# Will this change to a Trainium2 kernel pass its check?

The kernel runs 3 model parts in a row (retnet, t5enc, opt) on the 8 cores of one Trainium2 chip. It is written with Tile and Bass and kept as a source tree under src/, which a build step joins into one file. The check builds it, runs it in the instruction-level simulator with the race detector on, and compares the outputs with a reference. The source before the change passes.

## The change

~~~diff
--- a/src/common/handover.py
+++ b/src/common/handover.py
@@ -5,6 +5,7 @@
         self.arrival = None
     def give(self, block, b, c0=0, c1=OWN):
         self.arrival = block.gather((self.landing(b)[:, :, c0:c1], self.own(b)[:, c0:c1]), read=block.take())
+        return self.arrival
 class Output:
     def __init__(self, nc, ids, out):
         self.nc, self.ids, self.out = nc, ids, out
--- a/src/retnet/ffn.py
+++ b/src/retnet/ffn.py
@@ -24,17 +24,17 @@
     turn_rows(L, L.hr[b][:, 0], L.hid[b], "hidden")
 def share_hid(L, b):
     own, sibling = (rows(L.hr[b][:, slot]) for slot in range(2))
-    L.ffn_block.pair(sibling, own, L.ffn_block.take(), L.ffn_block.take())
+    L.arrival = L.ffn_block.pair(sibling, own, L.ffn_block.take(), L.ffn_block.take())
 def down_proj(L, b):
     pair = lambda k, i: (L.hr[b][:, k // NE, k % NE, :], L.wdn[k][:, :, i * P : (i + 1) * P])
     total = PartialSum(L, "d", NE, pair, "out")
     total.run()
     y = L.tile("yp", [P, PAIRS, 2, P])
     total.leave(y, L.x1[b])
-    L.ffn_block.scatter(L.parts[b], y, slice(0, 2), L.ffn_block.take(), L.ffn_block.take())
+    L.arrival = L.ffn_block.scatter(L.parts[b], y, slice(0, 2), L.ffn_block.take(), L.ffn_block.take())
 def finish(L, b):
     add_parts(L.nc, L.next.own(b), L.x1[b][:], L.parts[b])
-    L.next.give(L.rows_block, b)
+    L.arrival = L.next.give(L.rows_block, b)
 def store(L, b):
     L.output.store(b, L.next.landing(b))
 
--- a/src/retnet/outproj.py
+++ b/src/retnet/outproj.py
@@ -23,5 +23,5 @@
     if b in EARLY:
         L.mix_block.gather((L.x1r[b][:], L.x1s[b][:]))
     else:
-        L.ffn_block.gather((L.x1r[b][:], L.x1s[b][:]), read=L.ffn_block.take())
+        L.arrival = L.ffn_block.gather((L.x1r[b][:], L.x1s[b][:]), read=L.ffn_block.take())
 
--- a/src/retnet/steps.py
+++ b/src/retnet/steps.py
@@ -14,8 +14,7 @@
 qk5 gate4 M4 rope5 O0 v5 V5 X0 O1 s5 fade5 g5 G5 X1
 pv5 ln5 o2 gate5 r2 T5 close
 """
-FFN = "open_ffn m5 O3 X2 U0 X3 O4 H0 U1 X4 O5 X5 close"
-LAST = "open_rows U2 H1 D0 U3 H2 D1 F0 U4 H3 D2 F1 U5 H4 D3 F2"
+FFN = "open_ffn m5 O3 X2 U0 X3 O4 H0 U1 X4 O5 H1 X5 hold close open_rows U2"
 class RetNet(Layer):
     def __init__(self, program):
         super().__init__(program, "retnet", 0, PLACES, SETS)
@@ -56,6 +55,7 @@
     "T": attention.turn_mix, "m": attention.share_mix, "M": chain(attention.turn_mix, attention.share_mix),
     "o": outproj.project_mix, "r": outproj.residual, "O": chain(outproj.project_mix, outproj.residual),
     "X": outproj.send_x1, "U": chain(ffn.second_rms, ffn.up_proj, ffn.gelu),
+    "hold": lambda L: L.stream.hold(L.arrival),
     "H": chain(ffn.turn_hid, ffn.share_hid), "D": ffn.down_proj, "F": ffn.finish, "S": ffn.store,
 }
 
--- a/src/schedule.py
+++ b/src/schedule.py
@@ -7,9 +7,14 @@
 from src.t5enc import plan as t5enc_plan
 from src.t5enc import steps as t5enc
 RETNET_TO_T5ENC = (
-    ("t5enc", "load_bias load_up gains x0"), ("retnet", "H5 D4 F3"), ("t5enc", "x1"), ("retnet", "D5 F4"),
-    ("t5enc", "x2 kp0,0 r0 ke0,0"), ("retnet", "F5 close S0 S1 S2 S3"), ("t5enc", "q0,0 x3 k1,0 q1,0 x4 x5"),
-    ("retnet", "S4 S5"), ("t5enc", "load_gate load_out kp0,1 r1 ke0,1"),
+    ("t5enc", "wk0"), ("retnet", "D0 hold"), ("t5enc", "wk1"), ("retnet", "H2 hold"), ("t5enc", "wq0"),
+    ("retnet", "U3 D1 hold"), ("t5enc", "wq1"), ("retnet", "H3 F0 U4 D2 hold"), ("t5enc", "wv0"),
+    ("retnet", "H4 hold"), ("t5enc", "wv1"), ("retnet", "F1 U5"), ("t5enc", "gains x0"),
+    ("retnet", "H5 hold"), ("t5enc", "bias0"), ("retnet", "D3 hold"), ("t5enc", "bias1"),
+    ("retnet", "F2 D4 hold"), ("t5enc", "bias2"), ("retnet", "F3"), ("t5enc", "x1"),
+    ("retnet", "D5 hold"), ("t5enc", "bias3"), ("retnet", "F4"), ("t5enc", "x2 kp0,0 r0 ke0,0"),
+    ("retnet", "F5 hold close"), ("t5enc", "q0,0 x3 k1,0 q1,0 load_up load_out"),
+    ("retnet", "S0 S1 S2 S3"), ("t5enc", "x4 x5"), ("retnet", "S4 S5"), ("t5enc", "load_gate kp0,1 r1 ke0,1"),
 )
 keep_apart(
     retnet_plan.PLACES, "hr parts yp wdn wdn3 x1 x1_early",
@@ -26,8 +31,7 @@
     "rows xn_full w0 h m mix hid stats res1 bias mask eps bn mv rstd first_gb first_gb32 vrow vcol own_gb own_gb32")
 banks_apart(t5enc_plan.SETS, "down", opt_plan.SETS, "acc t")
 ORDER = (
-    ("retnet", "begin"), ("retnet", retnet.ATTENTION), ("t5enc", "load_kqv"), ("retnet", retnet.FFN),
-    ("t5enc", "tiles load_gains"), ("retnet", retnet.LAST),
+    ("retnet", "begin"), ("retnet", retnet.ATTENTION), ("t5enc", "tiles load_gains"), ("retnet", retnet.FFN),
     *RETNET_TO_T5ENC,
     ("t5enc", t5enc.ATTENTION), ("t5enc", t5enc.FFN),
     *T5ENC_TO_OPT,
--- a/src/t5enc/loads.py
+++ b/src/t5enc/loads.py
@@ -2,10 +2,12 @@
 from src.common.hw import CORES, KT, OWN, P
 from src.common.stream import Load
 from src.t5enc.config import FT, T, ZW
-def _projection(L, name):
-    tile = L.tile(name.replace("_", ""), [P, KT, OWN])
-    setattr(L, name.replace("_", ""), tile)
-    return Load(name, tile, tile[:], L.ins[name][:, :].rearrange("(a p) n -> p a n", p=P))
+def load_projection(L, kind, part):
+    n = KT // 2
+    tile = L.tile(f"w{kind}", [P, n, OWN], slot=part)
+    getattr(L, f"w{kind}").tiles[part * n] = tile
+    src = L.ins[f"w_{kind}"][part * n * P : (part + 1) * n * P, :].rearrange("(a p) n -> p a n", p=P)
+    L.stream.load(Load(f"w_{kind}{part}", tile, tile[:], src))
 def _bias_window(L, h):
     pb = L.ins["pos_bias"]
     window = bass.AP(tensor=pb.tensor if hasattr(pb, "tensor") else pb, offset=h * (2 * T - 1), ap=[[1, P], [1, ZW]])
@@ -16,11 +18,9 @@
     L.stream.load(
         Load("g_a", L.gv, L.gv[:], L.ins["g_a"][:].rearrange("(a n) -> a n", n=P)),
         Load("g_m", L.gv2, L.gv2[:], L.ins["g_m"][:].rearrange("(a n) -> a n", a=1)))
-def load_kqv(L):
-    L.stream.load(_projection(L, "w_k"), _projection(L, "w_q"), _projection(L, "w_v"))
-def load_bias(L):
-    L.Z = L.tiles("Z", [P, ZW])
-    L.stream.load(*(_bias_window(L, h) for h in range(4)))
+def load_bias(L, h):
+    L.Z[h] = L.tile("Z", [P, ZW], slot=h)
+    L.stream.load(_bias_window(L, h))
 def load_output_weights(L):
     L.wo = L.tile("wo", [P, KT, OWN])
     L.stream.load(Load("w_o", L.wo, L.wo[:], L.ins["w_o"][:, :].rearrange("(i p) n -> p i n", p=P)))
--- a/src/t5enc/plan.py
+++ b/src/t5enc/plan.py
@@ -20,7 +20,7 @@
         ("hidall0", ALL_HALF, FT), ("gs", 4 * HALF, 2), ("us", 4 * HALF, 2), ("ge", 4 * HALF, 2), ("hid", 2 * HALF, 4)),
     lay(R4 + 45056, ("Rh", 4 * T), ("hidall1_last", ALL_HALF)),
     lay(R5, ("wg", 2 * KT * FT * P)),
-    lay(PROJ, ("wk", 2 * KT * OWN), ("wq", 2 * KT * OWN), ("wv", 2 * KT * OWN)),
+    lay(PROJ, ("wk", KT * OWN, 2), ("wq", KT * OWN, 2), ("wv", KT * OWN, 2)),
     lay(PROJ, ("x1all1", 2 * ALL_HALF)),
     lay(R6, ("x1all0", 2 * ALL_HALF)),
     lay(R7, ("junk", ROWS)),
--- a/src/t5enc/qkv.py
+++ b/src/t5enc/qkv.py
@@ -5,7 +5,7 @@
     weights = {"k": L.wk, "q": L.wq}[which]
     cols = slice(h * HALF, (h + 1) * HALF)
     mine = slice(pair * P, (pair + 1) * P)
-    return Sum(L, which, [P, HALF], KT, lambda kt: (weights[:, kt, mine], L.xT[:, kt, cols]), "acc")
+    return Sum(L, which, [P, HALF], KT, lambda kt: (weights[kt][:, mine], L.xT[:, kt, cols]), "acc")
 def _evacuate(L, which, ps, pair, h):
     {"k": _evacuate_k, "q": _evacuate_q}[which](L, ps, pair, h)
 def project_kq(L, which, pair, h):
@@ -23,6 +23,6 @@
         out=L.qT[:, pair, h * TH : (h + 1) * TH, ::-1], in0=ps[:].rearrange("p (a b) -> p a b", b=P), scalar=0.125,
         in1=L.R[:, h * HALF : (h + 1) * HALF].rearrange("p (a b) -> p a b", b=P), op0=ALU.mult, op1=ALU.mult)
 def project_v(L, tt):
-    total = Sum(L, "v", [P, OWN], KT, lambda kt: (L.xT[:, kt, tt * P : (tt + 1) * P], L.wv[:, kt, :]), "acc")
+    total = Sum(L, "v", [P, OWN], KT, lambda kt: (L.xT[:, kt, tt * P : (tt + 1) * P], L.wv[kt]), "acc")
     return total.chunks(4, 0.52, lambda ps: times_rows(L.nc, L.v[:, tt, :], ps[:], L.rstd[:, tt : tt + 1]))
 
--- a/src/t5enc/steps.py
+++ b/src/t5enc/steps.py
@@ -2,6 +2,7 @@
 from src.common.hw import CORES, F32, OWN, P
 from src.common.program import Layer
 from src.common.steps import Fillers
+from src.common.stream import Pieces
 from src.t5enc import attention, ffn, loads, outproj, qkv, start
 from src.t5enc.config import FT, HALF, PAIRS, T, TT
 from src.t5enc.down import down, late_rows
@@ -26,7 +27,8 @@
         super().__init__(program, "t5enc", 1, PLACES, SETS)
         self.fill = Fillers()
         self.u = attention.units(self)
-        self.early, self.PT, self.y1, self.sq, self.gu = {}, {}, {}, {}, {}
+        self.wk, self.wq, self.wv = (Pieces() for _ in range(3))
+        self.early, self.Z, self.PT, self.y1, self.sq, self.gu = {}, {}, {}, {}, {}, {}
     def inlet(self):
         self.x = self.tile("x", [P, CORES, TT, OWN])
         self.xs = self.tile("xs", [P, TT, OWN])
@@ -55,8 +57,8 @@
 STEPS = {
     "open_first": open_first, "open_second": open_second, "open_hidden": open_hidden, "open_rows": open_rows,
     "close": lambda L: L.exchange.close(),
-    "tiles": start.start_tiles, "load_gains": loads.load_gains, "load_kqv": loads.load_kqv,
-    "load_bias": loads.load_bias, "load_out": loads.load_output_weights, "load_up": loads.load_up,
+    "tiles": start.start_tiles, "load_gains": loads.load_gains, "bias": loads.load_bias,
+    **{f"w{kind}": lambda L, part, kind=kind: loads.load_projection(L, kind, part) for kind in "kqv"}, "load_out": loads.load_output_weights, "load_up": loads.load_up,
     "load_gate": loads.load_gate, "load_down": loads.load_down,
     "gains": start.turn_gains, "x": start.take, "r": start.statistics,
     "k": lambda L, pair, h: now(L, qkv.project_kq(L, "k", pair, h)),
~~~

## Review

The change adds holds, splits the projection weights and reorders the handover. What do the stream's load, hold and Pieces do in src/common/stream.py, and on which queue and behind which waits do loads run?

~~~text
$ cat -n src/common/stream.py | sed -n '1,63p'
1	from contextlib import contextmanager
2	from itertools import groupby
3	from typing import NamedTuple
4	from src.common.order import after_all
5	LANES = {"bulk": 12, "paced": 3, "pool": 2}
6	LANDED = 16
7	class Load(NamedTuple):
8	    name: str
9	    tile: object
10	    out: object
11	    src: object
12	    queue: str = "sync"
13	class Pieces:
14	    def __init__(self, tiles=None):
15	        self.tiles = tiles or {}
16	    def __getitem__(self, k):
17	        first = max(n for n in self.tiles if n <= k)
18	        return self.tiles[first][:, k - first]
19	class Batch:
20	    def __init__(self, stream, lane, done):
21	        self.stream, self.lane, self.done = stream, lane, done
22	        self.counts, self.landed = {}, {}
23	    def issue(self, load):
24	        queue = getattr(self.stream.nc, load.queue)
25	        sem = self.stream.next_semaphore("pool" if load.queue == "gpsimd" else self.lane)
26	        count = self.counts.get(sem, 0)
27	        if count:
28	            queue.wait_ge(sem, count)
29	        queue.dma_start(out=load.out, in_=load.src).then_inc(sem, LANDED)
30	        self.counts[sem] = count + LANDED
31	        self.landed[load.name] = sem, self.counts[sem]
32	        self.done.setdefault(self.landed[load.name], []).extend([] if load.tile is None else [load.tile])
33	    def wait(self, engine, name):
34	        engine.wait_ge(*self.landed[name])
35	class Stream:
36	    def __init__(self, tc):
37	        self.tc, self.nc = tc, tc.nc
38	        self.rings = {lane: [tc.alloc_semaphore(f"{lane}{i}") for i in range(n)] for lane, n in LANES.items()}
39	        self.turns = dict.fromkeys(LANES, 0)
40	        self.held, self.counted = [], {}
41	    def hold(self, *instructions):
42	        self.held += instructions
43	    def next_semaphore(self, lane):
44	        ring, turn = self.rings[lane], self.turns[lane]
45	        self.turns[lane] += 1
46	        return ring[turn % len(ring)]
47	    @contextmanager
48	    def section(self, name, done=None, lane="bulk"):
49	        done = {} if done is None else done
50	        with self.tc.tile_critical(name=name, done=done) as marker:
51	            batch = Batch(self, lane, done)
52	            batch.marker = marker
53	            yield batch
54	        self.counted |= dict.fromkeys((sem.num for sem in batch.counts), marker)
55	    def load(self, *loads, lane="bulk", after=()):
56	        for _, group in groupby(loads, key=lambda one: id(one.tile)):
57	            group = list(group)
58	            with self.section(f"load_{group[0].name}", lane=lane) as batch:
59	                for one in group:
60	                    batch.issue(one)
61	            held, self.held, after = [*after, *self.held], [], ()
62	            after_all(self.tc, batch.marker, held, "held back for the exchanges beside it")
63	        return batch.marker
~~~

Stream.load runs each group in a critical section, by default on the sync queue and over the ring of 12 bulk semaphores, and hold delays just the next load's first group through after_all. The schedule also moves t5enc tiles and load_gains ahead of RetNet's FFN. What bytes do the t5enc tiles take in src/t5enc/plan.py, and which other t5enc tiles share them?

~~~text
$ cat -n src/t5enc/plan.py | sed -n '1,39p'
1	from src.common.arena import lay, plan
2	from src.common.floor import CONSTANTS, R1, R2, R3, R4, R5, R6, R7
3	from src.common.hw import CORES, D, KT, OWN, P
4	from src.t5enc.config import FT, HALF, PAIRS, T, TT, ZW
5	ALL_HALF = 2 * CORES * HALF
6	ROWS = 2 * D
7	PROJ = R5 + 20480
8	OWNED = R7 + 8256
9	PLACES = plan(
10	    lay(R1, ("x", TT * ROWS)),
11	    lay(R1, ("mixall", PAIRS * ALL_HALF, 2)),
12	    lay(R1, ("hidall1", ALL_HALF, FT - 1)),
13	    lay(R2, ("xT", 2 * KT * T)),
14	    lay(R2, ("wd", 2 * CORES * FT * OWN)),
15	    lay(R3, ("wu", 2 * KT * FT * P)),
16	    lay(R4,
17	        ("kT", 2 * PAIRS * T), ("qT", 2 * PAIRS * T), ("v", 2 * TT * OWN), ("Z", 2 * ZW, 4),
18	        ("SB", 4 * T, 3), ("P", 2 * T, 4), ("PT", 4 * TT * HALF, 2)),
19	    lay(R4,
20	        ("hidall0", ALL_HALF, FT), ("gs", 4 * HALF, 2), ("us", 4 * HALF, 2), ("ge", 4 * HALF, 2), ("hid", 2 * HALF, 4)),
21	    lay(R4 + 45056, ("Rh", 4 * T), ("hidall1_last", ALL_HALF)),
22	    lay(R5, ("wg", 2 * KT * FT * P)),
23	    lay(PROJ, ("wk", 2 * KT * OWN), ("wq", 2 * KT * OWN), ("wv", 2 * KT * OWN)),
24	    lay(PROJ, ("x1all1", 2 * ALL_HALF)),
25	    lay(R6, ("x1all0", 2 * ALL_HALF)),
26	    lay(R7, ("junk", ROWS)),
27	    lay(R7, ("wo", 2 * KT * OWN)),
28	    lay(R7 + ROWS, ("late_rows", ROWS)),
29	    lay(OWNED, ("xs", 2 * TT * OWN), ("x1res", 4 * T), ("mix", 2 * PAIRS * T), ("x1g", 4 * T), ("R", 4 * T)),
30	    lay(OWNED + 6144, ("yown", 2 * OWN, 4)),
31	    lay(OWNED + 9216, ("last_rows", ROWS // 2, 2), ("more_rows", ROWS)),
32	    lay(OWNED + 12288, ("ssall1", 4 * HALF)),
33	    lay(OWNED + 15360,
34	        ("sq", 2 * HALF, 2), ("flip", 2 * P), ("ones", 2 * P), ("gT", 4 * KT), ("gT2", 32), ("gv", 2 * P),
35	        ("gv2", 2 * OWN), ("ms", 32, 2), ("rstd", 32), ("newton", 32, 3), ("rstdh", 32), ("hi", 32, 2),
36	        ("lo", 32, 2), ("ssown", 4 * HALF), ("ssall0", 4 * HALF), ("nmax", 32, 4), ("rsum", 32, 4)),
37	    within=(0, CONSTANTS),
38	)
39	SETS = {"acc": (7, 6), "turned": (4, 5), "R": (3, 2), "down": (5, 6)}
~~~

The bytes of RetNet that stay live during the FFN are needed too. Where does src/retnet/plan.py place its tiles?

~~~text
$ cat -n src/retnet/plan.py | sed -n '1,39p'
1	from src.common.arena import lay, plan
2	from src.common.floor import CONSTANTS, R1, R3, R7
3	from src.common.hw import CORES, D, KT, OWN, P
4	from src.retnet.config import DK, DV, FIRST, H, LATER_WORDS, NB, NE, NJ, X1_WORDS
5	BLOCK_T = 2 * KT * P
6	MIX = 2 * H * NE * P
7	X1 = 2 * CORES * X1_WORDS
8	VALUES = 81920
9	TURNED = VALUES + 3 * X1
10	PROJ = TURNED + 24672
11	LATE = R7 - 5952
12	SCALARS = "bn mv ve negm rstd shift ss2 mse2 rs2".split()
13	PLACES = plan(
14	    lay(R1, ("own_rows", 1056), ("ones", 2 * P), ("ga8", 2 * OWN)),
15	    lay(R1 + 2048, ("xown", 2 * LATER_WORDS)),
16	    lay(R1 + 3 * MIX,
17	        ("xr", 3 * CORES * OWN * 2), ("cs", 2 * NB * P, 2), ("gap", 4 * NB * P), ("zero", 1024), ("squares", 1024)),
18	    lay(R1, ("mr", MIX, NB)),
19	    lay(R3, ("wo", 2 * H * NE * OWN), ("wup", 2 * CORES * NJ * DV)),
20	    lay(VALUES, ("V", 2 * DV, NB), ("qk", 8 * P, NB)),
21	    lay(VALUES, ("x1r", X1, 3)),
22	    lay(TURNED, ("xT", BLOCK_T, len(FIRST)), ("xall", 2 * CORES * LATER_WORDS)),
23	    lay(TURNED, ("wdn", BLOCK_T, 3), ("yp", 2 * D // 2, 2)),
24	    lay(TURNED + 4 * BLOCK_T + 2048, ("x1", 4 * OWN, NB - 2)),
25	    lay(PROJ,
26	        ("wq", 2 * KT * DK), ("wk", 2 * KT * DK), ("wv", 2 * KT * DV), ("wg", 2 * KT * DV),
27	        ("turn", 2 * NB * P, 2), ("rope", 8 * P, 4)),
28	    lay(PROJ, ("hr", 4 * DV, NB), ("parts", 6 * OWN, NB), ("x1r5", X1), ("hid", 2 * DV, 2)),
29	    lay(LATE,
30	        ("pT", 2 * NB * P, 2), ("mixg", 2 * DV, 2), *((name, 32, 2) for name in SCALARS),
31	        ("gaT", 64), ("own_cols", 32), ("sums", 64), ("ss", 32), ("ss_later", 32), ("mse", 32)),
32	    lay(R7, ("x1r_early", X1, 2), ("xs", 2 * NB * OWN), ("wdn3", BLOCK_T), ("x1_early", 4 * OWN, 2)),
33	    lay(R7 + 17472, ("fade", 4 * NB * P), ("sg", 2 * DV, 3)),
34	    lay(R7 + 23616,
35	        ("mixT", 2 * DV, 4), ("x1s", 2 * X1_WORDS, 3), ("x1b", 2 * OWN, 2), ("x1junk", 2 * OWN),
36	        ("rs", 32), ("rv", 32), ("leps", 32), ("mse16", 32)),
37	    within=(0, CONSTANTS),
38	)
39	SETS = {"any": tuple(range(8)), "out": (0, 1, 2, 3), "up": (4, 5), "hidden": (6, 7)}
~~~

Both plans use lay, whose rules were not in the lines read so far. How does src/common/arena.py allocate and reuse a slot, and what does keep_apart refuse?

~~~text
$ cat -n src/common/arena.py | sed -n '1,73p'
1	from math import prod
2	from typing import NamedTuple
3	import concourse.bass as bass
4	from concourse import mybir
5	from src.common.hw import BF, F32
6	SBUF_BYTES = 212832
7	BANKS, BANK_BYTES = 8, 2048
8	GRAIN = 32
9	class Place(NamedTuple):
10	    at: int
11	    size: int
12	    slots: int
13	def lay(at, *rows):
14	    places = {}
15	    for name, size, *slots in rows:
16	        size = -(-size // GRAIN) * GRAIN
17	        places[name] = Place(at, size, slots[0] if slots else 1)
18	        at += size * places[name].slots
19	    return places
20	def plan(*floors, within=(0, SBUF_BYTES)):
21	    table = {}
22	    for floor in floors:
23	        clash = table.keys() & floor.keys()
24	        assert not clash, f"placed twice: {sorted(clash)}"
25	        table |= floor
26	    for name, p in table.items():
27	        assert within[0] <= p.at and p.at + p.size * p.slots <= within[1], f"{name} is outside of {within}"
28	    return table
29	def keep_apart(held, held_names, early, early_names):
30	    for old in held_names.split():
31	        for new in early_names.split():
32	            a, b = held[old], early[new]
33	            apart = a.at + a.size * a.slots <= b.at or b.at + b.size * b.slots <= a.at
34	            assert apart, f"{new} is filled while {old} is held"
35	def banks_apart(held, held_sets, early, early_sets):
36	    taken = {bank for name in held_sets.split() for bank in held[name]}
37	    for name in early_sets.split():
38	        assert not taken & {*early[name]}, f"{name} shares banks with {held_sets}"
39	class Arena:
40	    def __init__(self, tc, stack):
41	        self.sbuf = stack.enter_context(tc.tile_pool(name="arena", bufs=1))
42	        self.psum = stack.enter_context(tc.tile_pool(name="banks", bufs=1, space=bass.MemoryType.PSUM))
43	        self.serial = 0
44	    def label(self, name):
45	        self.serial += 1
46	        return f"{name}_{self.serial}"
47	    def window(self, places, sets=None):
48	        return Window(self, places, sets or {})
49	class Window:
50	    def __init__(self, arena, places, sets):
51	        self.arena, self.places, self.sets = arena, places, sets
52	        self.turns = dict.fromkeys([*places, *sets], 0)
53	    def tile(self, name, shape, dtype=BF, slot=None, skip=0):
54	        place = self.places[name]
55	        size = prod(shape[1:]) * mybir.dt.size(dtype) + skip
56	        assert size <= place.size, f"{name}: {size} bytes do not fit in {place.size}"
57	        if slot is None:
58	            slot = self.turns[name] % place.slots
59	            self.turns[name] += 1
60	        assert 0 <= slot < place.slots, f"{name} has no slot {slot}"
61	        label = self.arena.label(name)
62	        return self.arena.sbuf.tile(shape, dtype, name=label, tag=label, offset=place.at + slot * place.size + skip)
63	    def tiles(self, name, shape, dtype=BF):
64	        return [self.tile(name, shape, dtype, slot=i) for i in range(self.places[name].slots)]
65	    def bank(self, name, shape, dtype=F32, at="any"):
66	        if isinstance(at, str):
67	            banks, turn = self.sets[at], self.turns[at]
68	            self.turns[at] += 1
69	            at = banks[turn % len(banks)]
70	        banks = -(-prod(shape[1:]) * mybir.dt.size(dtype) // BANK_BYTES)
71	        assert 0 <= at <= BANKS - banks, f"{name} reaches behind the last bank"
72	        label = self.arena.label(f"ps_{name}")
73	        return self.arena.psum.tile(shape, dtype, name=label, tag=label, offset=at * BANK_BYTES)
~~~

Every SBUF tile of a window gets its own label at an offset from lay, so sharing of bytes is left to Tile, and keep_apart compares just the listed names. Both plans count from R7, so the sizes decide. What values do the config constants of RetNet have?

~~~text
$ grep -rnE '^[A-Z][A-Za-z0-9_, ]* = ' src
src/retnet/config.py:2:T, H, DK, DV = 768, 8, 256, 512
src/retnet/config.py:3:NB = T // P
src/retnet/config.py:4:NJ = PAIR
src/retnet/config.py:5:NE = DV // P
src/retnet/config.py:6:EPS_RMS = 1e-6
src/retnet/config.py:7:EPS_LN = 1e-5
src/retnet/config.py:8:FIRST = (0, 1, 2)
src/retnet/config.py:9:LATER = NB - len(FIRST)
src/retnet/config.py:10:LATER_WORDS = LATER * (NJ * P + 2)
src/retnet/config.py:11:X1_WORDS = NJ * P + 2
src/retnet/config.py:12:EARLY = (0, 1)
src/retnet/start.py:7:XS_AFTER = "v4"
src/retnet/project.py:6:TILES = [(c, j) for c in range(CORES) for j in range(NJ)]
src/retnet/plan.py:5:BLOCK_T = 2 * KT * P
src/retnet/plan.py:6:MIX = 2 * H * NE * P
src/retnet/plan.py:7:X1 = 2 * CORES * X1_WORDS
src/retnet/plan.py:8:VALUES = 81920
src/retnet/plan.py:9:TURNED = VALUES + 3 * X1
src/retnet/plan.py:10:PROJ = TURNED + 24672
src/retnet/plan.py:11:LATE = R7 - 5952
src/retnet/plan.py:12:SCALARS = "bn mv ve negm rstd shift ss2 mse2 rs2".split()
src/retnet/plan.py:13:PLACES = plan(
src/retnet/plan.py:39:SETS = {"any": tuple(range(8)), "out": (0, 1, 2, 3), "up": (4, 5), "hidden": (6, 7)}
src/retnet/steps.py:9:ATTENTION = """
src/retnet/steps.py:17:FFN = "open_ffn m5 O3 X2 U0 X3 O4 H0 U1 X4 O5 X5 close"
src/retnet/steps.py:18:LAST = "open_rows U2 H1 D0 U3 H2 D1 F0 U4 H3 D2 F1 U5 H4 D3 F2"
src/retnet/steps.py:48:STEPS = {
src/retnet/start_pe.py:6:GRANULE = 4
src/retnet/start_pe.py:7:GRANULES = CORES * NJ // GRANULE
src/retnet/start_pe.py:8:ORDER = """
src/retnet/loads.py:6:ON_SP = "xa g0 v0 xb g1 v1 x1 g2 v2 g3 v3 x2 g4 v4 g5 v5 x3 g6 v6 g7 v7 cos sin q0 k0 q1 k1"
src/retnet/loads.py:7:ON_ACT = "ga gm ld"
src/retnet/loads.py:8:X_PARTS = {"xa": (0, 2, 0), "xb": (2, 3, 0), "x1": (0, 3, 1), "x2": (0, 3, 2), "x3": (0, 3, 3)}
src/schedule.py:9:RETNET_TO_T5ENC = (
src/schedule.py:18:T5ENC_TO_OPT = (
src/schedule.py:28:ORDER = (
src/common/arena.py:6:SBUF_BYTES = 212832
src/common/arena.py:7:BANKS, BANK_BYTES = 8, 2048
src/common/arena.py:8:GRAIN = 32
src/common/stream.py:5:LANES = {"bulk": 12, "paced": 3, "pool": 2}
(124 lines in all)
~~~

RetNet has T 768, H 8, DK 256, DV 512 and six blocks. The sizes of the t5enc tiles also need its own constants. What are T, TT, HALF, FT, PAIRS and ZW in src/t5enc/config.py?

~~~text
$ cat -n src/t5enc/config.py | sed -n '1,13p'
1	from src.common.attention import WIDTH as E
2	from src.common.hw import BY_RANK, OWN, P
3	T = 768
4	TT = T // P
5	HALF = T // 2
6	TH = HALF // P
7	PAIRS = OWN // (2 * E)
8	FT = 5
9	ZW = T + (TT - 1) * P
10	EPS = 1e-06
11	def input_shard_spec():
12	    columns = {name: (None, BY_RANK) for name in ("w_q", "w_k", "w_v", "w_o", "w_gate", "w_up", "w_down")}
13	    return columns | {"pos_bias": (BY_RANK, None), "g_m": (BY_RANK,)}
~~~

Which tiles does the t5enc tiles step allocate and write, now ahead of RetNet's FFN?

~~~text
$ cat -n src/t5enc/start.py | sed -n '1,48p'
1	from src.common.consts import flipped_identity
2	from src.common.hw import D, F32, KT, OWN, P
3	from src.common.norms import mean_square, rsqrt_pow, split, square_sum
4	from src.common.pe import times_gains, turned, vector_columns
5	from src.t5enc.config import EPS, HALF, PAIRS, T, TH, TT
6	def start_tiles(L):
7	    nc = L.nc
8	    L.ones = L.tile("ones", [P, P])
9	    nc.vector.memset(L.ones[:], 1.0)
10	    L.flip = L.tile("flip", [P, P])
11	    flipped_identity(nc, L.flip, L.ones)
12	    L.xT = L.tile("xT", [P, KT, T])
13	    L.ss = L.tile("ms", [P, TT], F32, slot=0)
14	    L.R = L.tile("R", [P, T], F32)
15	    L.kT = L.tile("kT", [P, PAIRS, T])
16	    L.qT = L.tile("qT", [P, PAIRS, TT, P])
17	    L.v = L.tile("v", [P, TT, OWN])
18	    L.rstd = L.tile("rstd", [P, TT], F32)
19	def turn_gains(L):
20	    L.gT = vector_columns(L, "gT", L.gv, "acc")
21	    L.gT2 = vector_columns(L, "gT2", L.gv2, "acc")
22	def take(L, tt):
23	    nc, n = L.nc, KT // 2
24	    for part in range(2):
25	        pieces = [L.x[:, kt // 2, tt, kt % 2 * P : (kt % 2 + 1) * P] for kt in range(part * n, (part + 1) * n)]
26	        ps = turned(L, pieces, "turned")
27	        kts = slice(part * n, (part + 1) * n)
28	        times_gains(nc, L.xT[:, kts, tt * P : (tt + 1) * P], ps[:], L.gT[:, kts])
29	    junk = L.tile("junk", [P, D // OWN, OWN])
30	    square_sum(nc, junk[:], L.x[:, :, tt, :], L.ss[:, tt : tt + 1], D**-0.5)
31	def statistics(L, h):
32	    nc, cols = L.nc, slice(h * TH, (h + 1) * TH)
33	    ms = L.tile("ms", [P, TH], F32, slot=1)
34	    mean_square(nc, ms[:], L.ss[:, cols], EPS, 1.0)
35	    rsqrt_pow(nc, L.rstd[:, cols], ms[:], L.minus_half)
36	    spread(L, split_rstd(L, L.rstd[:, cols], h), L.R[:, h * HALF : (h + 1) * HALF], "R")
37	def split_rstd(L, rstd, slot=0):
38	    hi, lo = (L.tile(name, [P, TH], slot=slot) for name in ("hi", "lo"))
39	    split(L.nc, hi[:], lo[:], rstd)
40	    return hi, lo
41	def spread(L, pair, out, bank):
42	    nc = L.nc
43	    ps = L.bank("R", [P, TH, P], F32, bank)
44	    for i in range(TH):
45	        for n, part in enumerate(pair):
46	            column = part[:, i : i + 1].broadcast_to([P, P])
47	            nc.tensor.matmul(ps[:, i, :], column, L.ident[:], start=n == 0, stop=n == 1)
48	    nc.scalar.copy(out, ps[:].rearrange("p a b -> p (a b)"))
~~~

The lines give ones at R7+25408 and flip at R7+25152, 256 bytes each, and mixT slots of 1024 from R7+23616, so slot 1 covers R7+24640 to R7+25664. Which slot does T5 fill in src/retnet/attention.py, and does m5 read it?

~~~text
$ cat -n src/retnet/attention.py | sed -n '1,46p'
1	from src.common.consts import fill_below
2	from src.common.exchange import rows, slots
3	from src.common.hw import ACT, ALU, F32, P
4	from src.common.norms import row_moments, rsqrt_pow
5	from src.common.pe import accumulate, columns_of, product, turned
6	from src.retnet.config import DV, NB, NE
7	def fade_table(L):
8	    L.fade = L.tile("fade", [P, NB * P], F32)
9	    L.nc.scalar.activation(L.fade[:], L.gap[:], ACT.Exp, scale=L.ld)
10	    fill_below(L.nc, L.fade[:, 0:P], 0.0)
11	def scores(L, b):
12	    L.st_ps[b] = [L.bank("scores", [P, 4, P]) for _ in range(0, b + 1, 4)]
13	    for d in range(b + 1):
14	        out = L.st_ps[b][d // 4][:, d % 4, :]
15	        accumulate(L.nc, out, [(L.qk[b - d][:, half, 1, :], L.qk[b][:, half, 0, :]) for half in range(2)])
16	def fade_scores(L, b):
17	    L.pT[b] = L.tile("pT", [P, NB, P])
18	    for i, ps in enumerate(L.st_ps[b]):
19	        n = min(4, b + 1 - 4 * i)
20	        L.nc.vector.tensor_tensor(
21	            out=L.pT[b][:, 4 * i : 4 * i + n, :], in0=ps[:, 0:n, :],
22	            in1=L.fade[:, 4 * i * P : (4 * i + n) * P].rearrange("p (d t) -> p d t", t=P), op=ALU.mult)
23	def values(L, b):
24	    L.mix_ps[b] = product(L, "mix", [P, DV], [(L.pT[b][:, d, :], L.V[b - d][:]) for d in range(b + 1)])
25	def norm_stats(L, b):
26	    nc = L.nc
27	    mv = row_moments(nc, L.window, ("bn", "mv"), L.mix_ps[b][:])
28	    ve, negm, rstd, shift = (L.tile(n, [P, 1], F32) for n in ("ve", "negm", "rstd", "shift"))
29	    nc.vector.tensor_tensor(out=ve[:], in0=mv[:, 1:2], in1=L.leps[:, b : b + 1], op=ALU.add)
30	    nc.vector.tensor_scalar_mul(negm[:], mv[:, 0:1], -1.0)
31	    rsqrt_pow(nc, rstd[:], ve[:], L.minus_half)
32	    nc.gpsimd.tensor_tensor(out=shift[:], in0=negm[:], in1=rstd[:], op=ALU.mult)
33	    L.ln[b] = rstd, shift
34	def norm_gate(L, b):
35	    rstd, shift = L.ln[b]
36	    L.mixg[b] = mix = L.tile("mixg", [P, DV])
37	    L.nc.scalar.activation(mix[:], L.mix_ps[b][:], ACT.Identity, scale=rstd[:], bias=shift[:])
38	    L.nc.vector.tensor_tensor(out=mix[:], in0=mix[:], in1=L.sg[b][:], op=ALU.mult)
39	def turn_rows(L, out, src, at="any"):
40	    ps = turned(L, columns_of(src, NE), at)
41	    L.nc.vector.tensor_copy(out=out, in_=ps[:])
42	def turn_mix(L, b):
43	    L.mixT[b] = L.tile("mixT", [P, NE, P])
44	    turn_rows(L, L.mixT[b][:], L.mixg[b])
45	def share_mix(L, b):
46	    L.mix_block.gather((slots(L.mr[b][:]), rows(L.mixT[b][:])))
~~~

The six blocks take mixT slots 0, 1, 2, 3, 0 and 1, so T5 fills R7+24640 to R7+25664, holding flip and ones, and m5 reads it after the moved tiles. Which lines of the docs define pool.tile(offset) and the wait between tiles at overlapping bytes?

~~~text
$ grep -rnE '(offset=[^d].*tile|tile.*offset=N|same bytes|share.? bytes|fixed offset|given offset|other bytes|explicit offset)' docs
(library or docs, not printed)
~~~

docs/trainium-docs/programming-models/02-tile.md lines 48 to 64 give the rules for tiles placed by offset, where a first write waits for users of earlier written tiles on the same bytes. What happens when the old tile is still read afterwards in program order?

~~~text
$ cat -n docs/trainium-docs/programming-models/02-tile.md | sed -n '44,80p'
(library or docs, not printed)
~~~

Line 48 of 02-tile.md makes a first write wait for the last use of the older tile on the same bytes. Since ones and flip are written at the tiles step, which engine does flipped_identity use, and is any scheduling mode in src set that changes the order?

~~~text
$ grep -rnE 'manual_schedule|tile_pool|def flipped_identity|affine_select|iota|scheduler|TileContext|priority|def load_gains|L\.gv2? =|gpsimd\.|def load_later|load_later' src
src/main.py:19:        with tc.manual_schedule():
src/retnet/start.py:13:    nc.gpsimd.memset(L.ones[:], 1.0)
src/retnet/start.py:15:    nc.gpsimd.iota(L.gap[:], pattern=[[1, NB * P]], base=0, channel_multiplier=-1, allow_small_or_imprecise_dtypes=True)
src/retnet/start.py:16:    nc.gpsimd.tensor_scalar_max(L.gap[:], L.gap[:], 0.0)
src/retnet/steps.py:7:from src.retnet.loads import load_later
src/retnet/steps.py:10:open_mix load_later V0 G0 V1 G1 V2 G2 rope0 qa1 qb1 s0 fade0 qc1 pv0 ln0 qd1 rope1 gate0
src/retnet/steps.py:50:    "load_later": load_later, "later_factors": project.later_factors,
src/retnet/attention.py:32:    nc.gpsimd.tensor_tensor(out=shift[:], in0=negm[:], in1=rstd[:], op=ALU.mult)
src/retnet/loads.py:36:def load_later(L):
src/common/arena.py:41:        self.sbuf = stack.enter_context(tc.tile_pool(name="arena", bufs=1))
src/common/arena.py:42:        self.psum = stack.enter_context(tc.tile_pool(name="banks", bufs=1, space=bass.MemoryType.PSUM))
src/common/consts.py:7:    nc.gpsimd.memset(tile[:], 0.0)
src/common/consts.py:8:    nc.gpsimd.affine_select(
src/common/consts.py:10:def flipped_identity(nc, tile, ones):
src/common/consts.py:11:    nc.gpsimd.affine_select(
src/common/consts.py:14:    nc.gpsimd.affine_select(
src/common/consts.py:17:    nc.gpsimd.affine_select(
src/common/consts.py:25:        nc.gpsimd.memset(self.minus_half[:], -0.5)
src/common/exchange.py:38:        count, reads = 0, self.tc.nc.gpsimd.remote_dma_broadcast_local_sem_inc
src/common/norms.py:15:    return nc.gpsimd.tensor_tensor(out=out, in0=x, in1=half, op=ALU.pow)
src/opt/state.py:59:        nc.gpsimd.memset(stats[:], 0.0)
src/opt/state.py:60:    nc.gpsimd.memset(L.mask[:], 0.0)
src/opt/state.py:65:        L.nc.gpsimd.memset(stat[:], 0.0)
src/t5enc/loads.py:13:def load_gains(L):
src/t5enc/loads.py:14:    L.gv = L.tile("gv", [KT, P])
src/t5enc/loads.py:15:    L.gv2 = L.tile("gv2", [1, OWN])
~~~

flipped_identity in src/common/consts.py runs on gpsimd, and src/main.py line 19 sets manual_schedule. Does manual scheduling keep program order on each engine, so that flip on GpSimd stays ahead of m5?

~~~text
$ grep -rnE 'manual_schedule|Deadlock detected' docs/trainium-docs/programming-models/02-tile.md
(library or docs, not printed)
~~~

Line 184 keeps the written order on each engine, line 206 gives the compile stop, and flip is a gpsimd affine_select. src/main.py line 19 opens manual_schedule with no engines list, so every engine keeps the written order; GpSimd for m5 is likely rather than read. Does the changed kernel's build stop on the mixT cycle, or end otherwise?

## Verdict

1. The change moves t5enc "tiles load_gains" ahead of RetNet's FFN, splits the projection loads and adds holds.
2. Bytes: mixT starts at R7+23616 with four slots of 1024. The six blocks use slots 0 1 2 3 0 1, so T5 holds R7+24640 to R7+25664. In src/t5enc/plan.py lines 33 and 34, flip lies at R7+8256+15360+1536=R7+25152 and ones at R7+25408, 256 bytes each: both inside.
3. Before: m5 (src/retnet/attention.py line 46, reading mixT) was written ahead of start_tiles. Now start_tiles lines 9 and 11 come first, after T5 filled the slot.
4. 02-tile.md line 48: a first write waits for the older tile's last use. That use is m5, written later. src/main.py line 19 fixes the order on every engine. flip is an affine_select on gpsimd (src/common/consts.py line 11) and waits for m5, whose gather is likely also on GpSimd, behind flip. Line 206 of the page names the result: a build stop for deadlock. If the send were not counted as a use, a bad read would follow; this weighs less.
5. Holds: src/common/stream.py lines 61 and 62 tie just the next load's first group to an earlier written arrival; no cycle was seen.
6. Open: gv2 on mixT slot 2. It weighs less.

Forecast: deadlock.

## The check

~~~text
tile_stack_retnet_t5enc_opt.py: 51 modules, 2382 lines
E   concourse.bass_interp.DeadlockException: Deadlock detected!
E   Tile ones_205_1569 (needed by I-1570, InstMemset from src/t5enc/start.py:9) is waiting for a slot of tag 'ones_205' (without tag= or offset=, a tile's tag is its name) of pool 'arena' (bufs=1); live tiles on the bytes of that tag's free slots: mixT_203_1562.
E   Tile ps_u_241_1664 (needed by I-1665, InstMatmult from src/common/pe.py:5) is waiting for a slot of tag 'ps_u_241' (without tag= or offset=, a tile's tag is its name) of pool 'banks' (bufs=1); live tiles on the bytes of that tag's free slots: ps_turned_237_1651.
E   If tiles on the same bytes must be live at the same time, give one of them other bytes, for example with offset= or a larger ring window.
Core 0 deadlocked waiting for tile slot ones_205_1569 (space=SB, bytes=32768, tag=Some("ones_205_arena_95")) in I-1570
Core 0 deadlocked waiting for tile slot ps_u_241_1664 (space=PSUM, bytes=262144, tag=Some("ps_u_241_banks_98")) in I-1665
(cores stuck: [0]; every core's waits and its program are in check.log)
1 failed
~~~

## Finding the cause

The build stops at ones against mixT, as the verdict held; ps_u waiting for ps_turned is likely a follower behind the blocked Vector queue. The moved load_out also fills wo at 181248 ahead of x4 and x5, whose junk lies there. When is wo last used in src/t5enc/outproj.py?

~~~text
$ cat -n src/t5enc/outproj.py | sed -n '1,44p'
1	from src.common.exchange import ROWS_TO_ALL
2	from src.common.hw import ACT, ALU, CORES, F32, P
3	from src.common.norms import mean_square, rsqrt_newton, split
4	from src.common.pe import Sum, accumulate, product
5	from src.t5enc.config import EPS, HALF, TH
6	from src.t5enc.start import split_rstd, spread
7	def project_mix(L, half, m, pair):
8	    if pair == 0:
9	        mixed = lambda p, r: (L.wo[:, 2 * r + p, m::2], L.mixall[half][:, p, r, :])
10	        L.y1[half, m] = Sum(L, "y", [P, HALF], 2 * CORES, lambda i: mixed(*divmod(i, CORES)), "acc", ends=False)
11	    L.y1[half, m].run(CORES)
12	    acc = L.y1[half, m].ps
13	    if pair == 1:
14	        for i in range(TH):
15	            rows = L.xs[:, half * TH + i, m::2]
16	            L.nc.tensor.matmul(acc[:, i * P : (i + 1) * P], rows, L.ident[:], start=False, stop=i == TH - 1)
17	def finish_x1(L, half, m):
18	    nc, acc = L.nc, L.y1[half, m].ps
19	    cols = slice(half * HALF, (half + 1) * HALF)
20	    own = L.x1g[:, m, cols]
21	    nc.vector.tensor_scalar(out=own, in0=acc[:], scalar1=L.gT2[:, m : m + 1], scalar2=None, op0=ALU.mult)
22	    L.exchange.block.gather((L.x1all[half][:, m, :, :], own))
23	    sq = L.sq[half, m] = L.tile("sq", [P, HALF], slot=m)
24	    nc.scalar.activation(sq[:], acc[:], ACT.Square)
25	    nc.scalar.copy(L.x1res[:, m, cols], acc[:])
26	def square_sums(L, half, bank):
27	    nc = L.nc
28	    sp = product(L, "ss", [1, HALF], [(L.ones[:, 0:1], L.sq[half, m][:]) for m in range(2)], bank)
29	    own = L.tile("ssown", [1, 2, HALF])
30	    split(nc, own[:, 0, :], own[:, 1, :], sp[:])
31	    every = L.ssall[half][:].rearrange("r c t -> r (c t)")
32	    L.exchange.block.gather((every, own[:].rearrange("p c t -> p (c t)")), pattern=ROWS_TO_ALL)
33	def rstd_chain(L, half, bank):
34	    nc = L.nc
35	    tp = L.bank("total", [P, TH], F32, bank)
36	    for i in range(TH):
37	        parts = [(L.ssall[half][:, c, i * P : (i + 1) * P], L.ones[0:CORES, 0:1]) for c in range(2)]
38	        accumulate(nc, tp[:, i : i + 1], parts)
39	    ms = L.tile("ms", [P, TH], F32, slot=1)
40	    mean_square(nc, ms[:], tp[:], EPS)
41	    root = L.tile("rstdh", [P, TH], F32)
42	    L.second_pair = split_rstd(L, rsqrt_newton(nc, L.window, "newton", ms[:], root[:]))
43	def rstd_spread(L, half, bank):
44	    spread(L, L.second_pair, L.Rh[:, half * HALF : (half + 1) * HALF], bank)
~~~

Z has become a dict keyed by head. Does src/t5enc/attention.py index Z by head alone, and which step first reads each of its four slots?

~~~text
$ cat -n src/t5enc/attention.py | sed -n '1,67p'
1	from src.common.attention import exponentials, half, negate_and_shift, normalize, pair_mix, pair_scores
2	from src.common.hw import BF, F32, I32, P
3	from src.t5enc.config import E, HALF, PAIRS, T, TH, TT
4	class Unit:
5	    def __init__(self, L, index, side, pair, col):
6	        self.L, self.index, self.side, self.pair, self.col = L, index, side, pair, col
7	        self.tt = side * TH + col
8	    def scores(self):
9	        L = self.L
10	        self.S = [L.bank("S", [P, 2, 512], F32, 2 * a) for a in range(2)]
11	        for c in range(2):
12	            keys = L.kT[:, self.pair, c * HALF : (c + 1) * HALF]
13	            pair_scores(L.nc, [S[:, c, 0:HALF] for S in self.S], L.qT[:, self.pair, self.tt, :], keys)
14	    def bias_max(self):
15	        L = self.L
16	        self.neg, self.nmax = [], []
17	        lo = (TT - 1 - self.tt) * P
18	        cut = lambda ap: ap.rearrange("p (c r) -> p c r", c=2)
19	        for a in range(2):
20	            neg, nmax = L.tile("SB", [P, T], F32), L.tile("nmax", [P, 1], F32)
21	            bias = cut(L.Z[2 * self.pair + a][:, lo : lo + T])
22	            negate_and_shift(L.nc, cut(neg[:]), nmax[:], self.S[a][:, :, 0:HALF], bias, -1.0)
23	            self.neg.append(neg)
24	            self.nmax.append(nmax)
25	    def exp(self):
26	        L = self.L
27	        self.P, self.sums = [], []
28	        for a in range(2):
29	            p, rsum = L.tile("P", [P, T]), L.tile("rsum", [P, 1], F32)
30	            exponentials(L.nc, p[:], rsum[:], self.neg[a][:], self.nmax[a][:])
31	            self.P.append(p)
32	            self.sums.append(rsum)
33	    def normalize(self):
34	        for p, sums in zip(self.P, self.sums):
35	            normalize(self.L.nc, p[:], sums[:])
36	    def transpose(self):
37	        L, nc = self.L, self.L.nc
38	        if self.col == 0:
39	            L.PT[self.pair, self.side] = L.tile("PT", [P, 2, TT, HALF], slot=self.pair)
40	        banks = [L.bank("PT", [P, 2, TT, E], BF, 4 + g) for g in range(2)]
41	        for a in range(2):
42	            for rt in range(TT):
43	                for g in range(2):
44	                    probs = self.P[a][half(g), rt * P : (rt + 1) * P]
45	                    nc.tensor.transpose(banks[g][:, a, rt, :], probs, L.flip[half(g), half(1 - g)])
46	        for g in range(2):
47	            first = self.col * P + E * (1 - g)
48	            dst = L.PT[self.pair, self.side][:, :, :, first : first + E]
49	            nc.scalar.copy(dst.bitcast(I32), banks[g][:].bitcast(I32))
50	def units(L):
51	    order = [(h, p, c) for h in range(2) for p in range(PAIRS) for c in range(TH)]
52	    return [Unit(L, i, *which) for i, which in enumerate(order)]
53	def unit_step(L, i, budget=0.0):
54	    L.u[i].scores()
55	    if i >= 2:
56	        L.u[i - 2].transpose()
57	    L.u[i].bias_max()
58	    L.u[i].exp()
59	    if i >= 1:
60	        L.u[i - 1].normalize()
61	    L.fill.run(budget)
62	def mix(L, pair, side):
63	    acc = L.bank("mix", [P, HALF], F32, "acc")
64	    pair_mix(L.nc, acc, L.v, L.PT[pair, side], pair, range(TT))
65	    own = L.mixown[:, pair, side * HALF : (side + 1) * HALF]
66	    L.nc.vector.tensor_copy(own, acc[:])
67	    L.mixed = L.exchange.block.gather((L.mixall[side][:, pair], own))
~~~

The loads in the changed tree decide which tile takes the pending hold when the tiles step moves. How do load_gains, load_up and load_gate in src/t5enc/loads.py call the stream, and on which queue?

~~~text
$ cat -n src/t5enc/loads.py | sed -n '1,46p'
1	import concourse.bass as bass
2	from src.common.hw import CORES, KT, OWN, P
3	from src.common.stream import Load
4	from src.t5enc.config import FT, T, ZW
5	def load_projection(L, kind, part):
6	    n = KT // 2
7	    tile = L.tile(f"w{kind}", [P, n, OWN], slot=part)
8	    getattr(L, f"w{kind}").tiles[part * n] = tile
9	    src = L.ins[f"w_{kind}"][part * n * P : (part + 1) * n * P, :].rearrange("(a p) n -> p a n", p=P)
10	    L.stream.load(Load(f"w_{kind}{part}", tile, tile[:], src))
11	def _bias_window(L, h):
12	    pb = L.ins["pos_bias"]
13	    window = bass.AP(tensor=pb.tensor if hasattr(pb, "tensor") else pb, offset=h * (2 * T - 1), ap=[[1, P], [1, ZW]])
14	    return Load(f"bias{h}", L.Z[h], L.Z[h][:], window)
15	def load_gains(L):
16	    L.gv = L.tile("gv", [KT, P])
17	    L.gv2 = L.tile("gv2", [1, OWN])
18	    L.stream.load(
19	        Load("g_a", L.gv, L.gv[:], L.ins["g_a"][:].rearrange("(a n) -> a n", n=P)),
20	        Load("g_m", L.gv2, L.gv2[:], L.ins["g_m"][:].rearrange("(a n) -> a n", a=1)))
21	def load_bias(L, h):
22	    L.Z[h] = L.tile("Z", [P, ZW], slot=h)
23	    L.stream.load(_bias_window(L, h))
24	def load_output_weights(L):
25	    L.wo = L.tile("wo", [P, KT, OWN])
26	    L.stream.load(Load("w_o", L.wo, L.wo[:], L.ins["w_o"][:, :].rearrange("(i p) n -> p i n", p=P)))
27	def _hidden_rows(L, name):
28	    return L.ins[name][:, :].rearrange("(r p m) n -> p r (m n)", p=P, m=2)
29	def _load_hidden(L, name, place):
30	    tile = L.tile(place, [P, KT, FT * P])
31	    setattr(L, place, tile)
32	    rows = tile[:].rearrange("p (r m) n -> p r (m n)", m=2)
33	    L.stream.load(*(
34	        Load(f"{name}{a}", tile, rows[:, a : a + 4], _hidden_rows(L, name)[:, a : a + 4]) for a in (0, 4)))
35	def load_up(L):
36	    _load_hidden(L, "w_up", "wu")
37	def load_gate(L):
38	    _load_hidden(L, "w_gate", "wg")
39	def load_down(L):
40	    L.wd = L.tile("wd", [P, CORES * FT, OWN])
41	    src = L.ins["w_down"][:, :].rearrange("(r p j) n -> p r (j n)", p=P, j=FT)
42	    dst = L.wd[:].rearrange("p (r j) n -> p r (j n)", j=FT)
43	    parts = [slice(a, a + 2) for a in range(0, CORES, 2)]
44	    L.stream.load(*(Load(f"w_down{r.start}", L.wd, dst[:, r, :], src[:, r, :]) for r in parts), after=[L.last_mm])
~~~

How do the lines of ORDER and RETNET_TO_T5ENC read in src/schedule.py now?

~~~text
$ cat -n src/schedule.py | sed -n '9,44p'
9	RETNET_TO_T5ENC = (
10	    ("t5enc", "wk0"), ("retnet", "D0 hold"), ("t5enc", "wk1"), ("retnet", "H2 hold"), ("t5enc", "wq0"),
11	    ("retnet", "U3 D1 hold"), ("t5enc", "wq1"), ("retnet", "H3 F0 U4 D2 hold"), ("t5enc", "wv0"),
12	    ("retnet", "H4 hold"), ("t5enc", "wv1"), ("retnet", "F1 U5"), ("t5enc", "gains x0"),
13	    ("retnet", "H5 hold"), ("t5enc", "bias0"), ("retnet", "D3 hold"), ("t5enc", "bias1"),
14	    ("retnet", "F2 D4 hold"), ("t5enc", "bias2"), ("retnet", "F3"), ("t5enc", "x1"),
15	    ("retnet", "D5 hold"), ("t5enc", "bias3"), ("retnet", "F4"), ("t5enc", "x2 kp0,0 r0 ke0,0"),
16	    ("retnet", "F5 hold close"), ("t5enc", "q0,0 x3 k1,0 q1,0 load_up load_out"),
17	    ("retnet", "S0 S1 S2 S3"), ("t5enc", "x4 x5"), ("retnet", "S4 S5"), ("t5enc", "load_gate kp0,1 r1 ke0,1"),
18	)
19	keep_apart(
20	    retnet_plan.PLACES, "hr parts yp wdn wdn3 x1 x1_early",
21	    t5enc_plan.PLACES, "x xs xT wk wq wv Z kT qT v junk ones flip gv gv2 gT gT2 ms rstd hi lo")
22	banks_apart(retnet_plan.SETS, "out", t5enc_plan.SETS, "turned acc")
23	T5ENC_TO_OPT = (
24	    ("opt", "tiles vectors"), ("t5enc", t5enc.LAST), ("opt", "w_q w_k table columns0 columns1"),
25	    ("t5enc", "D0 D1 D2 hold_rows"), ("opt", "w_v w_o consts n0"), ("t5enc", "close"), ("opt", "open"),
26	    ("t5enc", "D3"), ("opt", "t0 n1"), ("t5enc", "D4"), ("opt", "t1 n2"), ("t5enc", "D5,0,2 D5,1,2"),
27	    ("opt", "t2 late_consts"),
28	)
29	keep_apart(
30	    t5enc_plan.PLACES, "hidall1 hidall1_last wd x1res yown late_rows more_rows last_rows", opt_plan.PLACES,
31	    "rows xn_full w0 h m mix hid stats res1 bias mask eps bn mv rstd first_gb first_gb32 vrow vcol own_gb own_gb32")
32	banks_apart(t5enc_plan.SETS, "down", opt_plan.SETS, "acc t")
33	ORDER = (
34	    ("retnet", "begin"), ("retnet", retnet.ATTENTION), ("t5enc", "tiles load_gains"), ("retnet", retnet.FFN),
35	    *RETNET_TO_T5ENC,
36	    ("t5enc", t5enc.ATTENTION), ("t5enc", t5enc.FFN),
37	    *T5ENC_TO_OPT,
38	    ("opt", "plan finish close"),
39	)
40	def trace(layers):
41	    steps = {"retnet": retnet.STEPS, "t5enc": t5enc.STEPS, "opt": opt.STEPS}
42	    for name, order in ORDER:
43	        run(layers[name], order, steps[name])
~~~

The order of the sync queue matters for load_out beside the stores. Which engine runs the store of Output and square_sum's junk write, by the lines of src/common?

~~~text
$ grep -rnE 'def store|def square_sum|dma_start|accum_out|nc\.sync|def section' src/common
src/common/handover.py:12:    def store(self, block, src, c0=0, c1=OWN, engine="sync"):
src/common/handover.py:16:        getattr(self.nc, engine).dma_start(out=dst, in_=src, cond=self.ids.rank(engine) == 0)
src/common/stream.py:29:        queue.dma_start(out=load.out, in_=load.src).then_inc(sem, LANDED)
src/common/stream.py:48:    def section(self, name, done=None, lane="bulk"):
src/common/order.py:14:    here = tc.nc.sync.nop()
src/common/attention.py:18:        out=out, in0=scores, in1=bias, scale=scale, scalar=3.0e38, op0=ALU.add, op1=ALU.min, accum_out=nmax)
src/common/attention.py:20:    return nc.scalar.activation(out, negated, ACT.Exp, bias=nmax, scale=-1.0, accum_out=sums)
src/common/norms.py:2:def square_sum(nc, junk, src, total, scale=1.0):
src/common/norms.py:3:    return nc.scalar.activation(junk, src, ACT.Square, scale=scale, accum_out=total)
~~~

project_mix reads wo, in t5enc.ATTENTION after S5, so load_out ahead of x4 makes junk wait on a later use; Z is indexed by head and all four are loaded first; loads and store default to sync; square_sum writes junk on Scalar. Does the kernel pass with both orders restored?

The message names ones_205 (src/t5enc/start.py line 9) waiting for mixT_203. T5 filled mixT slot 1, bytes 205888 to 206912; flip at 206400 and ones at 206656 lie inside. The changed line 34 of src/schedule.py writes tiles ahead of FFN, whose m5 still sends that mixT, and manual_schedule keeps that order on each engine. The wait of ps_u for ps_turned is likely a follower, as turned rows are copied on the blocked Vector. The changed line 16 sets the same trap later: load_out fills wo, 181248 to 189440, then x4 and x5 write junk, 181248 to 185344, while project_mix reads wo still later, in t5enc.ATTENTION. Tiles and load_gains go after FFN, and load_out goes back behind S5.

~~~diff
--- a/src/schedule.py
+++ b/src/schedule.py
@@ -13,8 +13,8 @@
     ("retnet", "H5 hold"), ("t5enc", "bias0"), ("retnet", "D3 hold"), ("t5enc", "bias1"),
     ("retnet", "F2 D4 hold"), ("t5enc", "bias2"), ("retnet", "F3"), ("t5enc", "x1"),
     ("retnet", "D5 hold"), ("t5enc", "bias3"), ("retnet", "F4"), ("t5enc", "x2 kp0,0 r0 ke0,0"),
-    ("retnet", "F5 hold close"), ("t5enc", "q0,0 x3 k1,0 q1,0 load_up load_out"),
-    ("retnet", "S0 S1 S2 S3"), ("t5enc", "x4 x5"), ("retnet", "S4 S5"), ("t5enc", "load_gate kp0,1 r1 ke0,1"),
+    ("retnet", "F5 hold close"), ("t5enc", "q0,0 x3 k1,0 q1,0 load_up"),
+    ("retnet", "S0 S1 S2 S3"), ("t5enc", "x4 x5"), ("retnet", "S4 S5"), ("t5enc", "load_gate load_out kp0,1 r1 ke0,1"),
 )
 keep_apart(
     retnet_plan.PLACES, "hr parts yp wdn wdn3 x1 x1_early",
@@ -31,7 +31,7 @@
     "rows xn_full w0 h m mix hid stats res1 bias mask eps bn mv rstd first_gb first_gb32 vrow vcol own_gb own_gb32")
 banks_apart(t5enc_plan.SETS, "down", opt_plan.SETS, "acc t")
 ORDER = (
-    ("retnet", "begin"), ("retnet", retnet.ATTENTION), ("t5enc", "tiles load_gains"), ("retnet", retnet.FFN),
+    ("retnet", "begin"), ("retnet", retnet.ATTENTION), ("retnet", retnet.FFN), ("t5enc", "tiles load_gains"),
     *RETNET_TO_T5ENC,
     ("t5enc", t5enc.ATTENTION), ("t5enc", t5enc.FFN),
     *T5ENC_TO_OPT,
~~~

The build likely gets past both tile-slot cycles and the kernel passes with matching outputs. The hold after X5 then falls on the g_a load, with wk0 behind it on the sync queue. The remaining risk is in the ring of 12 bulk semaphores, which three projection loads more now turn.

~~~text
tile_stack_retnet_t5enc_opt.py: 51 modules, 2382 lines
Relative error of output 0 in the simulator: 4.563e-03
Relative error of output 1 in the simulator: 6.275e-03
Relative error of output 2 in the simulator: 7.923e-03
1 passed
~~~

The fix was run again with one part left out at a time (lines of the changed kernel):
- src/schedule.py:16: needed; without it: E   concourse.bass_interp.DeadlockException: Deadlock detected!
- src/schedule.py:34: needed; without it: E   concourse.bass_interp.DeadlockException: Deadlock detected!

## Why

In src/schedule.py the change wrote t5enc's tiles step ahead of RetNet's FFN. T5 had filled mixT slot 1, R7+24640 to R7+25664, which m5 in FFN still had to send; ones, at R7+25408, lies inside. The build stopped with ones_205 waiting for a slot while mixT_203 was live. flip is made from ones on gpsimd; that m5's gather stood behind it there is likely, not printed. The change also put load_out ahead of x4 and x5, although wo covers junk's bytes and project_mix reads wo later. Without line 16 or line 34 of the fix a deadlock came back; those short messages name no tile, so wo against junk is likely.

In these runs, versions with tiles before m5 or load_out before x4 deadlocked; those with tiles after m5 and load_out after x5 passed.

Read before the verdict: src/common/stream.py:1-63, src/t5enc/plan.py:1-39, src/retnet/plan.py:1-39, src/common/arena.py:1-73, src/t5enc/config.py:1-13, src/t5enc/start.py:1-48, src/retnet/attention.py:1-46, docs/trainium-docs/programming-models/02-tile.md:44-80.
